# Will this change to a Trainium2 kernel pass its check?

The kernel runs 3 model parts in a row (opt350, modernb, gemma1b) on the 8 cores of one Trainium2 chip. It is written with Tile and Bass and kept as a source tree under src/, which a build step joins into one file. The check builds it, runs it in the instruction-level simulator with the race detector on, and compares the outputs with a reference. The source before the change passes.

## The change

~~~diff
--- a/src/common/lanes.py
+++ b/src/common/lanes.py
@@ -7,7 +7,7 @@
     time: float
 FLIGHT = 7
 FLIGHT_MAIN = 9
-FLIGHTS = {"o_mix0": 5.0, "o_gather0": 7.0, "o_mix1": 7.0, "o_ffn0": 7.0, "o_gather1": 8.0, "m_keys0": 9.0, "o_ffn1": 7.0, "m_ffnf": 6.0, "g_qkv": 6.0, "m_share": 6.0, "g_swap": 7.0}
+FLIGHTS = {"o_mix0": 5.0, "o_gather0": 7.0, "o_mix1": 7.0, "o_ffn0": 7.0, "o_gather1": 8.0, "m_keys0": 9.0, "o_ffn1": 7.0, "m_ffnf": 6.0, "g_qkv": 6.0, "m_share": 6.0, "g_swap": 6.0}
 SOON = -0.5
 WARM_MOST = 6
 LEAD = 1.5
@@ -48,7 +48,7 @@
                 if key in kw:
                     self.meter.arena.was_read(kw[key].tensor.name)
             if self.name != "gpsimd" and self.meter.section is None:
-                self.meter.last_made = made
+                self.meter.last_of[self.meter.arena.lane] = made
                 if self.name == "tensor":
                     self.meter.last_pe = made
             return made
@@ -58,7 +58,7 @@
         self.real, self.arena = nc, arena
         self.busy = dict.fromkeys(("tensor", "vector", "scalar", "gpsimd"), 0.0)
         self.engines = {name: Engine(self, name, getattr(nc, name)) for name in self.busy}
-        self.ready, self.last, self.last_pe, self.last_made, self.section = 0.0, None, None, None, None
+        self.ready, self.last, self.last_pe, self.last_of, self.section = 0.0, None, None, {}, None
     def __getattr__(self, name):
         return self.engines[name] if name in self.engines else getattr(self.real, name)
     def spend(self, engine, us):
--- a/src/common/stream.py
+++ b/src/common/stream.py
@@ -36,7 +36,7 @@
         arena = self.ctx.arena
         for name in self.behind.get(exchange, "").split():
             here, arena.now = arena.now, arena.phase_of[arena.bufs[name].born]
-            self.load(name, self.queue.pop(name)(), after=self.ctx.nc.last_made)
+            self.load(name, self.queue.pop(name)(), after=self.ctx.nc.last_of[arena.lane])
             arena.now = here
     def need(self, *names):
         assert not any(name in self.queue for name in names), f"{names} are needed before schedule.LOADS starts them"
--- a/src/gemma1b/attention.py
+++ b/src/gemma1b/attention.py
@@ -75,15 +75,5 @@
         if i % 6 == 5:
             yield FREE
     yield
-    m = A("g_m")
-    nc.vector.tensor_scalar(out=m[:], in0=out[:], scalar1=rec[:64], scalar2=None, op0=ALU.mult)
-    yield
-    ps = A.bank([128, 2, 64], BF16)
-    for c in range(2):
-        nc.tensor.transpose(ps[:, c], m[:, c * 128 : (c + 1) * 128], ctx.consts.ident[:64, :64])
-    yield
-    mixT = A.work("g_mixT", [128, HEADS, 2, SEQ], BF16, bufs=1)
-    nc.vector.tensor_copy(out=mixT[:], in_=ps[:].rearrange("p c (b j) -> p j c b", b=SEQ)[:, :HEADS])
-    ctx.g["mixT"] = mixT
-    yield
+    nc.vector.tensor_scalar(out=A("g_m")[:], in0=out[:], scalar1=rec[:64], scalar2=None, op0=ALU.mult)
 
--- a/src/gemma1b/ffn.py
+++ b/src/gemma1b/ffn.py
@@ -1,22 +1,29 @@
-from src.common.base import ALU, BF16
+from src.common.base import ACT, ALU, BF16
 from src.common.gelu import gelu_times, load_table
 from src.common.lanes import SENT
-from src.gemma1b.config import FC, FT, KC
+from src.gemma1b.config import FC, FT, HEADS, KC, SEQ, TOK
 from src.gemma1b.tiled import matmul_tiled, row_rstd, transposed, zero_bank
 def exchange_mix(ctx):
-    mixT, mixR = ctx.g["mixT"], ctx.arena("g_mixR")
-    stat = ctx.arena("g_mixS")
-    ctx.nc.real.gpsimd.memset(stat[:], 0.0)
+    m, mixR = ctx.arena("g_m"), ctx.arena("g_mixR")
+    for b in range(SEQ):
+        ctx.exchange.send("g_mix", mixR[32 * b : 32 * b + 32], m[32 * b : 32 * b + HEADS], gather="R j c -> S (R j) c")
+    ctx.exchange.arrive("g_mix")
+    ctx.nc.real.gpsimd.memset(ctx.arena("g_mixS")[:], 0.0)
     ctx.g["y"] = zero_bank(ctx)
-    ctx.exchange.send("g_mix", mixR[:].rearrange("p r k b -> p r (k b)"), mixT[:].rearrange("p j c b -> p (j c b)"), gather="R p f -> S p R f")
-    ctx.exchange.arrive("g_mix")
     yield SENT
 def project(ctx):
     yield ctx.stream.need("g_wo")
     nc, A = ctx.nc, ctx.arena
     mixR = A("g_mixR")
+    ps = A.bank([128, 2, 64], BF16)
+    for c in range(2):
+        nc.tensor.transpose(ps[:, c], mixR[:, c * 128 : (c + 1) * 128], ctx.consts.ident[:64, :64])
+    yield
     stat = A("g_mixS")
-    nc.vector.tensor_copy(out=stat[:, :, :16].rearrange("p k (r b) -> p k r b", b=2), in_=mixR[:].rearrange("p r k b -> p k r b"))
+    out = stat[:, :, :TOK].rearrange("p (j c) (r b) -> p c j r b", c=2, b=SEQ)
+    source = ps[:].rearrange("p c (b r j) -> p c j r b", b=SEQ, j=HEADS)
+    nc.vector.tensor_copy(out=out[:, 0], in_=source[:, 0])
+    nc.scalar.activation(out=out[:, 1], in_=source[:, 1], func=ACT.Copy)
     yield
     y, wo = ctx.g["y"], A("g_wo")
     matmul_tiled(ctx, y, lambda j, at, width: [(stat[:, k], wo[:, k, at : at + width]) for k in range(8)])
--- a/src/gemma1b/plan.py
+++ b/src/gemma1b/plan.py
@@ -14,7 +14,7 @@
     Buf("g_wgate", (128, KC, FH), BF16, "g_load_o", "g_up", over="g_k"),
     Buf("g_wo", (128, 8, D), BF16, "g_load_w", "g_proj"),
     Buf("g_wdown", (FC, 8, D), BF16, "g_load_d", "g_down", over="m_wq m_wk"),
-    Buf("g_wup", (128, KC, FH), BF16, "g_load_o", "g_up"),
+    Buf("g_wup", (128, KC, FH), BF16, "g_load_u", "g_up"),
     Buf("g_vectors", (6, 128), BF16, "o_load", "g_tables"),
     Buf("g_gain_rows", (4, D), BF16, "o_load", "g_tables"),
     Buf("g_p", (128, 1152), BF16, "g_scores", "g_mix"),
@@ -28,8 +28,8 @@
     Buf("g_vwide", (TOK, SEQ, 8, HD // 8), BF16, "g_in", "g_rope"),
     Buf("g_vn", (1, SEQ, HD), BF16, "g_in", "g_mix"),
     Buf("g_pT", (128, 9, 128), BF16, "g_mix", "g_mix"),
-    Buf("g_m", (64, HD), BF16, "g_mix", "g_mix"),
-    Buf("g_mixR", (128, 8, 8, 2), BF16, "switch", "g_proj"),
+    Buf("g_m", (64, HD), BF16, "g_mix", "g_swap"),
+    Buf("g_mixR", (64, HD), BF16, "switch", "g_proj"),
     Buf("g_mixS", (128, 8, 32), BF16, "g_swap", "g_proj"),
     Buf("g_gelu", (128, FT), F32, "g_up", "g_up"),
     Buf("g_hid", (128, FT), BF16, "g_up", "g_up"),
--- a/src/schedule.py
+++ b/src/schedule.py
@@ -31,7 +31,7 @@
     ("m_load_a", "o_proj0 o_gather0 o_ffn0", "o_xT1 gains0 windows o_qkv1 ropes o_attn1", ""),
     ("m_load_f g_load_k", "o_sum0 m_norm0 m_qkv0 m_keys0", "o_attn1b o_mix1 gains1 o_proj1 o_gather1", "g_tables"),
     ("g_load_w", "m_attnf m_projf m_ffnf m_sumf g_in", "o_ffn1 o_sum1", ""),
-    ("", "g_qkv g_rope", "room o_y00 switch", "g_keys"),
+    ("g_load_u", "g_qkv g_rope", "room o_y00 switch", "g_keys"),
     ("g_load_o", "g_scores g_mix", "m_norm1 m_qkv1 room2", ""),
     ("g_load_d", "g_swap g_proj", "m_keys1 o_y01", ""),
     ("", "g_up g_down g_out", "m_attn1 m_proj1 m_share m_ffn m_sum", "m_proj0"),
@@ -44,7 +44,7 @@
     "g_swap": "switch", "g_up": "m_qkv1", "m_attn1": "m_keys0", "m_proj0": "attended0",
     "m_share": "m_proj0",
 }
-FASTER = {"g_up": "m_attn1", "m_sum": "g_out", "o_sum0": "o_proj1"}
+FASTER = {"g_up": "m_attn1", "o_sum0": "o_proj1"}
 REQUIRES = {name: f"{NEEDS.get(name, '')} {FASTER.get(name, '')}" for name in {**NEEDS, **FASTER}}
 TURNS = {"o_ffn0": ("o_attn1b", "o_mix1")}
 LOADS = {
~~~

## Review

The change moves the transpose of the attention mix behind the exchange, gives g_wup a new load name, g_load_u, in the existing row of g_qkv, drops the m_sum entry of FASTER, and keys last_made by lane. The first question is how src/schedule.py lists phases, lanes, loads and required orders around g_load_u and g_swap.

~~~text
$ cat -n src/schedule.py | sed -n '1,80p'
1	from contextlib import ExitStack
2	from types import SimpleNamespace
3	from src.common.arena import Arena
4	from src.common.consts import Consts
5	from src.common.exchange import Exchange
6	from src.common.lanes import FLIGHTS, FREE, Lanes, Meter, ordered
7	from src.common.pipeline import Pipeline, Steps
8	from src.common.stream import Stream
9	from src.gemma1b import attention as g_attention
10	from src.gemma1b import ffn as g_ffn
11	from src.gemma1b import finish as g_finish
12	from src.gemma1b import load as g_load
13	from src.gemma1b import plan as g_plan
14	from src.gemma1b import qkv as g_qkv
15	from src.modernb import attention as m_attention
16	from src.modernb import ffn as m_ffn
17	from src.modernb import finish as m_finish
18	from src.modernb import keys as m_keys
19	from src.modernb import load as m_load
20	from src.modernb import plan as m_plan
21	from src.modernb import qkv as m_qkv
22	from src.modernb import tables as m_tables
23	from src.modernb.config import FAST, SET0, SET1
24	from src.opt350 import attention, ffn, finish, load, proj, qkv
25	from src.opt350 import plan as opt_plan
26	from src.opt350.config import BLOCKS
27	B0, B1 = BLOCKS
28	PHASES = [
29	    ("o_load", "", "", ""),
30	    ("", "", "o_qkv0 o_attn0", ""),
31	    ("m_load_a", "o_proj0 o_gather0 o_ffn0", "o_xT1 gains0 windows o_qkv1 ropes o_attn1", ""),
32	    ("m_load_f g_load_k", "o_sum0 m_norm0 m_qkv0 m_keys0", "o_attn1b o_mix1 gains1 o_proj1 o_gather1", "g_tables"),
33	    ("g_load_w", "m_attnf m_projf m_ffnf m_sumf g_in", "o_ffn1 o_sum1", ""),
34	    ("", "g_qkv g_rope", "room o_y00 switch", "g_keys"),
35	    ("g_load_o", "g_scores g_mix", "m_norm1 m_qkv1 room2", ""),
36	    ("g_load_d", "g_swap g_proj", "m_keys1 o_y01", ""),
37	    ("", "g_up g_down g_out", "m_attn1 m_proj1 m_share m_ffn m_sum", "m_proj0"),
38	    ("", "", "m_out", ""),
39	]
40	PHASE_OF = {name: i for i, row in enumerate(PHASES) for names in row for name in names.split()}
41	NEEDS = {
42	    "o_gather0": "gains0", "m_norm0": "windows ropes", "o_y00": "m_ffnf", "g_scores": "g_keys", "switch": "m_ffnf o_ffn1",
43	    "g_qkv": "g_tables switch", "g_keys": "m_keys0", "m_keys1": "switch g_keys",
44	    "g_swap": "switch", "g_up": "m_qkv1", "m_attn1": "m_keys0", "m_proj0": "attended0",
45	    "m_share": "m_proj0",
46	}
47	FASTER = {"g_up": "m_attn1", "m_sum": "g_out", "o_sum0": "o_proj1"}
48	REQUIRES = {name: f"{NEEDS.get(name, '')} {FASTER.get(name, '')}" for name in {**NEEDS, **FASTER}}
49	TURNS = {"o_ffn0": ("o_attn1b", "o_mix1")}
50	LOADS = {
51	    "o_x100": "m_wq m_wk", "o_mix1": "m_wv", "o_part0": "m_wo", "o_x111": "m_wgate m_wup m_wdown g_wqkv",
52	    "m_keys0": "g_k", "m_partf": "g_v g_wo", "m_keys1": "g_wgate g_wdown g_wup",
53	}
54	def stages(ctx):
55	    attend1, attend1b, attend1c = attention.in_parts(ctx, B1)
56	    return {
57	        "o_qkv0": lambda: [ctx.consts.products(), qkv.transpose_x(ctx, B0), ctx.consts.more_products(), qkv.qkv(ctx, B0, ctx.columns.turn)],
58	        "o_attn0": lambda: [attention.attend(ctx, B0.tiles), proj.exchange_mix(ctx, B0)],
59	        "gains0": lambda: [load.early_gains(ctx, B0)],
60	        "gains1": lambda: [load.early_gains(ctx, B1)],
61	        "o_xT1": lambda: [qkv.transpose_x(ctx, B1)],
62	        "windows": lambda: [m_tables.windows(ctx)],
63	        "ropes": lambda: [m_tables.ropes(ctx)],
64	        "g_tables": lambda: [g_load.constants(ctx)],
65	        "o_qkv1": lambda: [qkv.qkv(ctx, B1)],
66	        "o_proj0": lambda: [proj.project(ctx, B0)],
67	        "o_gather0": lambda: [proj.gather_x1(ctx, B0)],
68	        "o_ffn0": lambda: [ffn.up(ctx, B0), ffn.down(ctx, B0)],
69	        "o_attn1": lambda: [attend1()],
70	        "o_attn1b": lambda: [attend1b()],
71	        "o_sum0": lambda: [finish.gains(ctx, B0), finish.finish(ctx, B0)],
72	        "o_mix1": lambda: [attend1c(), proj.exchange_mix(ctx, B1)],
73	        "m_norm0": lambda: [m_keys.send_fast_rows(ctx), m_qkv.norm(ctx, SET0)],
74	        "m_qkv0": lambda: [m_qkv.qkv(ctx, SET0)],
75	        "m_keys0": lambda: [m_keys.exchange(ctx, SET0)],
76	        "o_proj1": lambda: [proj.project(ctx, B1)],
77	        "o_gather1": lambda: [proj.gather_x1(ctx, B1)],
78	        "m_attnf": lambda: [m_attention.attend_fast(ctx)],
79	        "m_projf": lambda: [m_ffn.project(ctx, FAST)],
80	        "m_ffnf": lambda: [m_ffn.fast_ffn(ctx)],
~~~

The phase table shows g_load_u would enter the row of g_qkv at line 34, one row before g_load_o, while the load entry of g_wup at line 52 stays behind m_keys1. The question here is how src/common/exchange.py sends and arrives, in particular how it treats many sends under one name.

~~~text
$ cat -n src/common/exchange.py | sed -n '1,80p'
1	from concourse import mybir
2	from concourse.libnrt import CoreAddress, get_dma_mask_from_physical, logical_to_physical_core_id
3	from src.common.base import CORES, GROUPS
4	CORES_OF_NODE = 128
5	class Exchange:
6	    def __init__(self, ctx, names, outs):
7	        self.tc, self.names, self.sent, self.stream = ctx.tc, names, {}, ctx.stream
8	        self.outs = outs
9	    def open(self, stack):
10	        outs = [out for out in self.outs]
11	        self.cc = stack.enter_context(self.tc.collective(replica_groups=GROUPS, shared_outs=outs, sems=len(self.names)))
12	        self.sems = dict(zip(self.names, self.cc.sems))
13	    def send(self, name, out, in_, *, gather=None, scatter=None, sizes=None):
14	        inc = self.cc.remote_dma_broadcast_einops(out, in_, remote_sem=self.sems[name], repeat=gather, rearrange=scatter, sizes=sizes)
15	        total, outs = self.sent.get(name, (0, []))
16	        self.sent[name] = (total + inc, outs + [out])
17	    def collect(self, name, parts):
18	        sem, tc = self.sems[name], self.tc
19	        for arm in tc.SwitchCoreId([mybir.EngineType.Pool], n=CORES_OF_NODE):
20	            rank = arm.logical % CORES
21	            root = logical_to_physical_core_id(arm.logical - rank, arm.node_id_4)
22	            to = CoreAddress.from_physical(root)
23	            mask = get_dma_mask_from_physical(arm.pa.phys, root)
24	            for slot, in_ in parts:
25	                self.cc.remote_dma(slot(rank), in_, remote_sem=sem, pid=to.pnc, routing_id=to.rid, dma_engine_mask=mask)
26	            if rank == 0:
27	                senders = (logical_to_physical_core_id(arm.logical + r, arm.node_id_4) for r in range(CORES))
28	                total = sum(get_dma_mask_from_physical(sender, root).bit_count() for sender in senders)
29	                self.cc.wait_inc(sem, total * len(parts), acquire=[slot(r) for slot, _ in parts for r in range(CORES)])
30	    def arrive(self, name):
31	        total, outs = self.sent.pop(name)
32	        self.cc.wait_inc(self.sems[name], total, acquire=outs)
33	        self.stream.sent(name)
~~~

Lines 13 to 33 of src/common/exchange.py showed that sends under one name add their increments and outs, and arrive passes the sum and all the outs to cc.wait_inc. The next question is how src/common/arena.py makes a buffer, which earlier holders it waits for, how banks rotate and what traced and was_read do.

~~~text
$ cat -n src/common/arena.py | sed -n '80,159p'
80	    def can_make(self, name):
81	        return all(self.bufs[q].dies in self.traced for q in self.before[name])
82	    def can_start(self, stage):
83	        return all(self.can_make(b.name) for b in self.bufs.values() if b.born == stage and b.name not in self.tiles)
84	    def blockers(self, stage):
85	        return {b.name: [q for q in self.before[b.name] if self.bufs[q].dies not in self.traced] for b in self.bufs.values() if b.born == stage and not self.can_make(b.name)}
86	    def open(self, stack):
87	        tc = self.tc
88	        self.pool = stack.enter_context(tc.tile_pool(name="plan", bufs=1))
89	        self.small = stack.enter_context(tc.tile_pool(name="work", bufs=2))
90	        self.banks = stack.enter_context(tc.tile_pool(name="banks", bufs=1, space=bass.MemoryType.PSUM))
91	    def __call__(self, name):
92	        b = self.bufs[name]
93	        lo, hi = self.phase_of[b.born], self.phase_of[b.dies]
94	        assert lo <= self.now <= hi, f"{name} lives in phases {lo}..{hi} ({b.born}..{b.dies}), used in {self.now}"
95	        if name not in self.tiles:
96	            busy = [q for q in self.before[name] if self.bufs[q].dies not in self.traced]
97	            assert not busy, f"{name} lies on bytes of {busy}, which are still in use"
98	            self.tiles[name] = self.pool.tile(list(b.shape), b.dtype, name=name, offset=self.offsets[name])
99	        return self.tiles[name]
100	    def slot(self, name):
101	        n = self.turns[name] = self.turns.get(name, -1) + 1
102	        t = self(name)
103	        return t[:, n % t.shape[1]]
104	    def work(self, name, shape, dtype, bufs=2):
105	        name = f"{name}_{self.lane}"
106	        return self.small.tile(list(shape), dtype, name=name, tag=name, bufs=bufs)
107	    def const(self, value):
108	        if value not in self.consts:
109	            t = self.consts[value] = self.small.tile([128, 1], F32, name=f"const{len(self.consts)}", bufs=1)
110	            self.tc.nc.gpsimd.memset(t[:], value)
111	        return self.consts[value]
112	    def bank(self, shape, dtype=F32, tag="any"):
113	        tag = {
114	            ("fast", "any"): "fast", ("fast", "mix"): "fast", ("fast", "x2"): "turn",
115	            ("main", "any"): "main", ("main", "x2"): "mix", ("side", "any"): "main", ("side", "x2"): "main",
116	        }.get((self.lane, tag), tag)
117	        if tag not in ("main", "borrowed"):
118	            at = {"fast": 4 + self.turns.get("fast", 0), "turn": 6, "mix": 7}[tag]
119	            if tag == "fast":
120	                self.turns["fast"] = 5 - at
121	            return self.bank_at(at, shape, dtype)
122	        return self.bank_at(self.take(1), shape, dtype)
123	    def next_bank(self, count=1):
124	        turns = [(self.bank_turn + k) % MAIN_BANKS for k in range(MAIN_BANKS)]
125	        free = lambda at: at % count == 0 and not {at, at + count - 1} & (self.unread | self.held)
126	        return next(filter(free, turns), None)
127	    def take(self, count):
128	        at = self.next_bank(count)
129	        assert at is not None, f"no bank is free: {self.unread} are not read yet, {self.held} are held"
130	        self.bank_turn = (at + count) % MAIN_BANKS
131	        self.unread |= {at, at + count - 1}
132	        self.bank_count[at] = count
133	        return at
134	    def idle_bank(self):
135	        at = self.next_bank()
136	        return None if at is None else self.bank_at(at, [128, BANK_F32], F32)
137	    def bank_pair(self):
138	        return self.bank_at(self.take(2), [128, 2 * BANK_F32], F32)
139	    def was_read(self, name):
140	        if name.startswith("bank"):
141	            at = int(name[4:].split("_")[0])
142	            self.unread -= {at, at + self.bank_count.get(at, 1) - 1}
143	    def hold(self, tile):
144	        self.held.add(int(tile[:].tensor.name[4:].split("_")[0]))
145	        return tile
146	    def free(self, tile):
147	        self.held.remove(int(tile[:].tensor.name[4:].split("_")[0]))
148	    def bank_at(self, at, shape, dtype):
149	        return self.banks.tile(list(shape), dtype, name=f"bank{at}", offset=at * BANK_F32 * 4)
~~~

The question here is how src/common/lanes.py records last_made, which the change keys by lane.

~~~text
$ cat -n src/common/lanes.py | sed -n '1,80p'
1	from dataclasses import dataclass
2	from concourse import mybir
3	FREE = "free"
4	SENT = "sent"
5	@dataclass(frozen=True)
6	class At:
7	    time: float
8	FLIGHT = 7
9	FLIGHT_MAIN = 9
10	FLIGHTS = {"o_mix0": 5.0, "o_gather0": 7.0, "o_mix1": 7.0, "o_ffn0": 7.0, "o_gather1": 8.0, "m_keys0": 9.0, "o_ffn1": 7.0, "m_ffnf": 6.0, "g_qkv": 6.0, "m_share": 6.0, "g_swap": 7.0}
11	SOON = -0.5
12	WARM_MOST = 6
13	LEAD = 1.5
14	HOP = 0.06
15	def columns(ap):
16	    n = 1
17	    for size in ap.shape[1:]:
18	        n *= size
19	    return n
20	def cost(engine, name, out, args, kw):
21	    n = columns(out)
22	    if engine == "tensor":
23	        n = max(64, out.shape[0] if name == "transpose" else n)
24	        tiles = 3 if kw.get("tile_position") is not None and kw["lhsT"].shape[1] <= 32 else 1
25	        return 0.02 + n * 0.52 / 1000 / tiles
26	    source = kw.get("in_", kw.get("in0"))
27	    narrow = source is not None and source.dtype == mybir.dt.bfloat16
28	    if engine == "vector":
29	        if name in ("tensor_reduce", "bn_stats"):
30	            n = columns(source)
31	        return 0.1 + n * (0.57 if name == "tensor_copy" and narrow else 1.06) / 1000
32	    if engine == "scalar":
33	        return (0.12 if narrow else 0.22) + n * 0.86 / 1000 + (0.09 if "accum_out" in kw else 0.0)
34	    return 0.1 + n * 2.4 / 1000
35	class Engine:
36	    SKIP = ("dma_start", "preload_act_table_set", "partition_id", "wait_ge")
37	    def __init__(self, meter, name, engine):
38	        self.meter, self.name, self.engine = meter, name, engine
39	    def __getattr__(self, name):
40	        call = getattr(self.engine, name)
41	        if name in self.SKIP or not callable(call):
42	            return call
43	        def counted(*args, **kw):
44	            out = kw["out"] if "out" in kw else args[0]
45	            self.meter.spend(self.name, cost(self.name, name, out, args, kw))
46	            made = call(*args, **kw)
47	            for key in ("in_", "in0", "in1"):
48	                if key in kw:
49	                    self.meter.arena.was_read(kw[key].tensor.name)
50	            if self.name != "gpsimd" and self.meter.section is None:
51	                self.meter.last_made = made
52	                if self.name == "tensor":
53	                    self.meter.last_pe = made
54	            return made
55	        return counted
56	class Meter:
57	    def __init__(self, nc, arena):
58	        self.real, self.arena = nc, arena
59	        self.busy = dict.fromkeys(("tensor", "vector", "scalar", "gpsimd"), 0.0)
60	        self.engines = {name: Engine(self, name, getattr(nc, name)) for name in self.busy}
61	        self.ready, self.last, self.last_pe, self.last_made, self.section = 0.0, None, None, None, None
62	    def __getattr__(self, name):
63	        return self.engines[name] if name in self.engines else getattr(self.real, name)
64	    def spend(self, engine, us):
65	        if self.last not in (None, engine):
66	            self.ready = max(self.ready, self.busy[self.last] + HOP)
67	        self.busy[engine] = max(self.busy[engine], self.ready) + us
68	        self.last = engine
69	    def lighter(self):
70	        return "vector" if self.busy["vector"] <= self.busy["scalar"] + 0.1 else "scalar"
71	class Lanes:
72	    def __init__(self, ctx):
73	        self.ctx, self.ready = ctx, {"fast": 0.0, "main": 0.0, "side": 0.0}
74	        self.ended = dict(self.ready)
75	    def at_least(self, time):
76	        busy = self.ctx.nc.busy
77	        for clock in (busy, self.ready):
78	            for name in clock:
79	                clock[name] = max(clock[name], time)
80	    def step(self, lane, stages):
~~~

The question here is how the rest of run in src/schedule.py drives the lanes to the end.

~~~text
$ cat -n src/schedule.py | sed -n '160,200p'
160	        ctx.exchange.open(ctx.collective)
161	        main = order(2)
162	        start, main = main[:2], main[2:]
163	        ctx.lanes.run({"fast": [], "main": start, "side": []}, REQUIRES)
164	        ctx.lanes.at_least(START)
165	        ctx.lanes.ready["fast"] = START + FLIGHTS["o_mix0"]
166	        ctx.lanes.run({"fast": order(1), "main": main, "side": order(3)}, REQUIRES, TURNS)
167	        assert not ctx.stream.queue, list(ctx.stream.queue)
168	def whole(make):
169	    for gen in make():
170	        yield from gen
~~~

The question here is what the old src/gemma1b/ffn.py does with y, mixS, mixR and the stream in exchange_mix, project, up and down.

~~~text
$ cat -n src/gemma1b/ffn.py | sed -n '1,80p'
1	from src.common.base import ALU, BF16
2	from src.common.gelu import gelu_times, load_table
3	from src.common.lanes import SENT
4	from src.gemma1b.config import FC, FT, KC
5	from src.gemma1b.tiled import matmul_tiled, row_rstd, transposed, zero_bank
6	def exchange_mix(ctx):
7	    mixT, mixR = ctx.g["mixT"], ctx.arena("g_mixR")
8	    stat = ctx.arena("g_mixS")
9	    ctx.nc.real.gpsimd.memset(stat[:], 0.0)
10	    ctx.g["y"] = zero_bank(ctx)
11	    ctx.exchange.send("g_mix", mixR[:].rearrange("p r k b -> p r (k b)"), mixT[:].rearrange("p j c b -> p (j c b)"), gather="R p f -> S p R f")
12	    ctx.exchange.arrive("g_mix")
13	    yield SENT
14	def project(ctx):
15	    yield ctx.stream.need("g_wo")
16	    nc, A = ctx.nc, ctx.arena
17	    mixR = A("g_mixR")
18	    stat = A("g_mixS")
19	    nc.vector.tensor_copy(out=stat[:, :, :16].rearrange("p k (r b) -> p k r b", b=2), in_=mixR[:].rearrange("p r k b -> p k r b"))
20	    yield
21	    y, wo = ctx.g["y"], A("g_wo")
22	    matmul_tiled(ctx, y, lambda j, at, width: [(stat[:, k], wo[:, k, at : at + width]) for k in range(8)])
23	    yield
24	    rstd = []
25	    yield from row_rstd(ctx, y[:], rstd)
26	    x4 = A("g_x4")
27	    nc.vector.scalar_tensor_tensor(out=y[:], in0=y[:], scalar=rstd[0], in1=ctx.g["g_a2"][:], op0=ALU.mult, op1=ALU.mult)
28	    nc.vector.tensor_tensor(out=x4[:], in0=y[:], in1=A("g_x")[:], op=ALU.add)
29	    yield
30	def up(ctx):
31	    yield ctx.stream.need("g_wgate", "g_wup")
32	    nc, A, x4, w = ctx.nc, ctx.arena, ctx.arena("g_x4"), [ctx.arena("g_wgate"), ctx.arena("g_wup")]
33	    rstd = []
34	    yield from row_rstd(ctx, x4[:], rstd)
35	    h, hT = A("g_h"), A("g_hT")
36	    nc.vector.scalar_tensor_tensor(out=h[:], in0=x4[:], scalar=rstd[0], in1=ctx.g["g_m"][:], op0=ALU.mult, op1=ALU.mult)
37	    yield
38	    yield from transposed(ctx, h, "g_hT")
39	    load_table(ctx)
40	    ps = A.bank([128, 2, FT])
41	    for n in range(2):
42	        for k in range(KC):
43	            for j in range(4):
44	                nc.tensor.matmul(out=ps[32 * j : 32 * j + 32, n], lhsT=hT[:, k], rhs=w[n][:, k, j * FT : (j + 1) * FT], start=k == 0, stop=k == KC - 1, tile_position=(0, 32 * j))
45	    g = A("g_gelu")
46	    hid = A("g_hid")
47	    gelu_times(ctx, hid[:], ps[:, 0], ps[:, 1], g[:])
48	    yield
49	    ctx.g["z"] = zero_bank(ctx)
50	    hidT = A("g_hidT")
51	    pst = A.bank([FC, 2, 128], BF16)
52	    for c in range(2):
53	        nc.tensor.transpose(pst[:, c], hid[:, c * FC : (c + 1) * FC], ctx.consts.ident[:])
54	    yield
55	    nc.vector.tensor_copy(out=hidT[:], in_=pst[:])
56	    yield
57	def down(ctx):
58	    yield ctx.stream.need("g_wdown")
59	    nc, A, w, hidT = ctx.nc, ctx.arena, ctx.arena("g_wdown"), ctx.arena("g_hidT")
60	    ps = ctx.g["z"]
61	    matmul_tiled(ctx, ps, lambda j, at, width: [(hidT[:, i % 2, 32 * (i // 2) : 32 * (i // 2) + 32], w[:, i, at : at + width]) for i in range(8)])
62	    yield
63	    nc.vector.tensor_copy(out=A("g_part")[:], in_=ps[:])
64	    yield
~~~

The question here is which row order of out the old src/gemma1b/attention.py produces in mix, since the new send slices rows 32 * b to 32 * b + HEADS.

~~~text
$ cat -n src/gemma1b/attention.py | sed -n '1,80p'
1	from src.common.base import ACT, ALU, AX, BF16, F32, MASKED
2	from src.common.lanes import FREE
3	from src.common.pe import copy
4	from src.gemma1b.config import CH, HD, HEADS, SEQ
5	HALF = 9
6	WIDTH = HALF * 128
7	def scores(ctx):
8	    nc, A, kT = ctx.nc, ctx.arena, ctx.arena("g_kT")
9	    qT, knT = ctx.g["qT"], ctx.g["kT"]
10	    banks = [(0, A.bank([128, 512])), (512, A.bank([128, 512])), (1024, A.hold(A.bank([128, WIDTH - 1024], tag="borrowed")))]
11	    nc.vector.memset(banks[2][1][64:], MASKED)
12	    for lo, out in banks:
13	        for c in range(2):
14	            for u in range(2):
15	                width = min(out.shape[1], (WIDTH if u == 0 else (CH - HALF) * 128) - lo)
16	                for b in range(SEQ):
17	                    rows = slice(64 * u + 32 * b, 64 * u + 32 * b + 32)
18	                    if width > 0:
19	                        rhs = kT[:, b, c, u * WIDTH + lo : u * WIDTH + lo + width]
20	                    else:
21	                        width, rhs = 0, knT[:, c, b : b + 1]
22	                    w = max(width, 1)
23	                    nc.tensor.matmul(out=out[rows, :w], lhsT=qT[:, c, b], rhs=rhs, start=c == 0, stop=c == 1, tile_position=(0, rows.start))
24	        yield FREE
25	    ctx.g["banks"] = banks
26	    yield
27	def fold(ctx, name, src, op):
28	    nc, A = ctx.nc, ctx.arena
29	    low = A.work(f"g_{name}_low", [64, 1], F32)
30	    nc.vector.tensor_copy(out=low[:], in_=src[64:])
31	    out = A.work(f"g_{name}_fold", [128, 1], F32)
32	    nc.vector.tensor_tensor(out=out[:64], in0=src[:64], in1=low[:], op=op)
33	    nc.vector.tensor_copy(out=out[64:], in_=out[:64])
34	    return out
35	def softmax(ctx):
36	    nc, A, p, banks = ctx.nc, ctx.arena, ctx.arena("g_p"), ctx.g["banks"]
37	    tops, sums = A.work("g_tops", [128, 3], F32), A.work("g_sums", [128, 3], F32)
38	    for i, (lo, s) in enumerate(banks):
39	        nc.vector.tensor_reduce(out=tops[:, i : i + 1], in_=s[:], axis=AX, op=ALU.max)
40	    top = A.work("g_top", [128, 1], F32)
41	    nc.vector.tensor_reduce(out=top[:], in_=tops[:], axis=AX, op=ALU.max, negate=True)
42	    top = fold(ctx, "top", top, ALU.min)
43	    yield
44	    for i, (lo, s) in enumerate(banks):
45	        nc.scalar.activation(out=p[:, lo : lo + s.shape[1]], in_=s[:], func=ACT.Exp, bias=top[:], scale=1.0, accum_out=sums[:, i : i + 1])
46	    A.free(banks[2][1])
47	    yield
48	    total = A.work("g_total", [128, 1], F32)
49	    nc.vector.tensor_reduce(out=total[:], in_=sums[:], axis=AX, op=ALU.add)
50	    total = fold(ctx, "total", total, ALU.add)
51	    rec = A.work("g_rec", [128, 1], F32)
52	    nc.vector.reciprocal(out=rec[:], in_=total[:])
53	    ctx.g["rec"] = rec
54	    yield FREE
55	def mix(ctx):
56	    yield ctx.stream.need("g_v")
57	    nc, A, p, v = ctx.nc, ctx.arena, ctx.arena("g_p"), ctx.arena("g_v")
58	    rec, vn = ctx.g["rec"], ctx.g["v"]
59	    pT = A("g_pT")
60	    for first, n in ((0, 5), (5, 4)):
61	        ps = A.bank([128, n, 128], BF16)
62	        for i in range(n):
63	            nc.tensor.transpose(ps[:, i], p[:, (first + i) * 128 : (first + i + 1) * 128], ctx.consts.ident[:])
64	        yield FREE
65	        copy(ctx, pT[:, first : first + n], ps[:])
66	    yield
67	    out = A.bank([64, HD])
68	    nc.vector.memset(out[:], 0.0)
69	    for i in range(CH + 1):
70	        u, c = divmod(i, HALF)
71	        for b in range(SEQ):
72	            rows, cols = slice(32 * b, 32 * b + HEADS), slice(64 * u + 32 * b, 64 * u + 32 * b + HEADS)
73	            lhsT, rhs = (pT[:, c, cols], v[:, b, i]) if i < CH else (pT[:1, c, cols], vn[:, b])
74	            nc.tensor.matmul(out=out[rows], lhsT=lhsT, rhs=rhs, start=i == 0, stop=i == CH, tile_position=(0, 32 * b))
75	        if i % 6 == 5:
76	            yield FREE
77	    yield
78	    m = A("g_m")
79	    nc.vector.tensor_scalar(out=m[:], in0=out[:], scalar1=rec[:64], scalar2=None, op0=ALU.mult)
80	    yield
~~~

Hazards so far: fast banks alternate between 4 and 5 (arena.py lines 118 to 121), so the new bank in project may push a later one onto y; the four-row partition gather; g_wup born earlier; last_of without a key; the lost m_sum order. Which banks do zero_bank, row_rstd and matmul_tiled take?

~~~text
$ cat -n src/gemma1b/tiled.py | sed -n '1,70p'
1	from src.common.base import ACT, BF16, F32
2	from src.common.norms import rsqrt
3	from src.gemma1b.config import D, EPS, SPLIT, WIDE
4	def row_rstd(ctx, src, out):
5	    nc, A = ctx.nc, ctx.arena
6	    junk = A("g_junk")
7	    part = A.work("g_ss", [128, 1], F32)
8	    nc.scalar.activation(out=junk[:], in_=src, func=ACT.Square, accum_out=part[:])
9	    yield
10	    ps = A.bank([128, 1])
11	    nc.tensor.matmul(out=ps[:], lhsT=ctx.consts.same[32][:], rhs=part[:], start=True, stop=True)
12	    yield
13	    out.append(rsqrt(nc, A, ps[:], 128, EPS, scale=1.0 / D))
14	    yield
15	def transposed(ctx, h, name):
16	    nc, A = ctx.nc, ctx.arena
17	    hT = A(name)
18	    ps = A.bank([128, 3, 128], BF16)
19	    for c in range(3):
20	        nc.tensor.transpose(ps[:, c], h[:, c * 128 : (c + 1) * 128], ctx.consts.ident[:])
21	    yield
22	    nc.vector.tensor_copy(out=hT[:, 0:3], in_=ps[:, :, 0:32])
23	    rest = ps[:, 0:2, 32:128].rearrange("p c (j t) -> p j c t", t=32)
24	    nc.scalar.activation(out=hT[:, 3:9].rearrange("p (j c) t -> p j c t", c=2), in_=rest, func=ACT.Copy)
25	    yield
26	def zero_bank(ctx, shape=(128, WIDE)):
27	    ps = ctx.arena.bank(list(shape))
28	    ctx.nc.vector.memset(ps[:], 0.0)
29	    return ps
30	def matmul_tiled(ctx, ps, pairs_of):
31	    todo = [pairs_of(j, at, width) for j, (at, width) in enumerate(SPLIT)]
32	    n = len(todo[0])
33	    for i in range(n):
34	        for j, (_, width) in enumerate(SPLIT):
35	            lhsT, rhs = todo[j][i]
36	            out = ps[32 * j : 32 * j + lhsT_cols(lhsT), :width]
37	            ctx.nc.tensor.matmul(out=out, lhsT=lhsT, rhs=rhs, start=i == 0, stop=i == n - 1, tile_position=(0, 32 * j))
38	def lhsT_cols(ap):
39	    n = 1
40	    for size in ap.shape[1:]:
41	        n *= size
42	    return n
~~~

The lines of tiled.py answer it: zero_bank (27) and row_rstd (10) call arena.bank with the default tag, and matmul_tiled takes none. For last_of, the question here is whether project in src/opt350/proj.py, on the fast lane, has recorded an instruction outside a section before o_x100 arrives, so that last_of has the key fast.

~~~text
$ cat -n src/opt350/proj.py | sed -n '1,42p'
1	from src.common.base import ALU
2	from src.common.lanes import FREE, SENT
3	from src.common.tiled import accumulate_tiled, normalize, row_stats, transpose_rows
4	from src.opt350.config import EPS, KC
5	from src.opt350.load import row_step
6	def exchange_mix(ctx, b):
7	    out, in_ = ctx.arena(f"o_mixR{b.i}")[:], ctx.arena("o_mixT")[:, b.cols]
8	    ctx.exchange.send(f"o_mix{b.i}", out, in_, scatter="R p (S t) -> S p R t", sizes=dict(S=8))
9	    ctx.exchange.arrive(f"o_mix{b.i}")
10	    yield SENT if b.i else FREE
11	def project(ctx, b):
12	    yield ctx.stream.need("o_wo")
13	    nc, A, consts, rows, i = ctx.nc, ctx.arena, ctx.consts, b.rows, b.i
14	    wo, mixR, x = A("o_wo"), A(f"o_mixR{i}"), A(f"o_xown{i}")
15	    y = A.bank([128, rows.width])
16	    held = b.i == 1 and A.hold(y)
17	    steps = [lambda j: (consts.ident[:, rows.part(j)], x[:]), row_step(ctx, b, "b_o")]
18	    steps += [lambda j, r=r: (mixR[:, r], wo[:, r, rows.cols(j)]) for r in range(KC)]
19	    accumulate_tiled(nc, rows, y, steps)
20	    A.traced.add(f"projected{i}")
21	    yield
22	    stats = []
23	    yield from row_stats(ctx, [(slice(0, 128), y[:])], b.own, EPS, stats)
24	    hat = A(f"o_hat{i}")
25	    normalize(nc, hat[:], y[:], *stats)
26	    held and A.free(held)
27	    yield
28	    ps = transpose_rows(ctx, hat, rows.chunks)
29	    yield
30	    t, x1T, n = A(f"o_x1Tg{i}"), A(f"o_x1T{i}"), rows.chunks // len(b.pieces)
31	    source = ps[:].rearrange("p c (j t) -> p j c t", t=b.own)
32	    for at, (name, piece) in enumerate(b.pieces.items()):
33	        c, shape = slice(at * n, at * n + n), [128, rows.ranges, n, b.own]
34	        cols = lambda name: ctx.columns(name).rearrange("p (j c) -> p j c", c=rows.chunks)[:, :, c].unsqueeze(3).to_broadcast(shape)
35	        view = lambda x: x[:, piece].rearrange("p (j c) t -> p j c t", c=n)
36	        nc.vector.tensor_tensor(out=view(t), in0=source[:, :, c], in1=cols("opt350_g_a"), op=ALU.mult)
37	        nc.vector.tensor_tensor(out=view(x1T), in0=view(t), in1=cols("opt350_b_a"), op=ALU.add)
38	        ctx.exchange.send(f"o_x1{i}{at}", A(name)[:], x1T[:, piece], gather="R p k t -> S p R k t")
39	        ctx.exchange.arrive(f"o_x1{i}{at}")
40	    yield
41	def gather_x1(ctx, b):
42	    keep_x1(ctx, b)
~~~

The printed lines show, on the fast lane, the bank order zero_bank at ffn.py line 10, the new bank in project, then tiled.py line 10: y on bank X, the transpose on Y, row_rstd on X again, so y is overlaid while live. Where do docs state what a tile with an offset over another does?

~~~text
$ grep -rnE 'offset=|overlap.*(tile|release)|releas|stale|older tile|tile slots?' docs
(library or docs, not printed)
~~~

The grep in docs pointed to docs/trainium-docs/programming-models/02-tile.md line 48 for tiles with offsets that may overlap. The question here is what the page says when an earlier overlaid tile is used again after the later tile was written.

~~~text
$ cat -n docs/trainium-docs/programming-models/02-tile.md | sed -n '44,68p'
(library or docs, not printed)
~~~

The printed lines show which calls take banks in ffn.py and tiled.py, but not rsqrt. The question here is whether rsqrt in src/common/norms.py, which row_rstd calls, takes a bank or touches other tiles before y is read again.

~~~text
$ cat -n src/common/norms.py | sed -n '1,40p'
1	from src.common.base import ACT, F32
2	def rsqrt(nc, arena, src, rows, eps, scale=1.0, n=1):
3	    rstd = arena.work(f"rstd{n}", [128, n], F32)
4	    nc.scalar.activation(out=rstd[:rows], in_=src, func=ACT.Ln, bias=arena.const(eps)[:rows], scale=scale)
5	    nc.scalar.activation(out=rstd[:rows], in_=rstd[:rows], func=ACT.Exp, scale=-0.5)
6	    return rstd[:rows]
~~~

The bank overlay on y is closed as firing; the SBUF plan stays open. The question for this run is whether the build stops on the cycle that the overlay makes.

## Verdict

1. The change moves the transpose of m from mix into project, so its PSUM bank is now taken after y = zero_bank (ffn.py line 10).
2. Fast-lane banks taken with the default tag alternate between 4 and 5 (arena.py lines 114 to 121). Before, y took X and row_rstd (tiled.py line 10) took the other bank Y, so y survived. Now y takes X, the transpose Y, and row_rstd X again.
3. y is still needed: the scalar_tensor_tensor at ffn.py line 27 reads y with rstd, which comes from that row_rstd bank through tiled.py lines 11 to 13. norms.py takes no bank.
4. Where tiles placed with offset= share bytes, Tile holds back a tile's first write until the last use of the tiles already written there (02-tile.md line 48). The row_rstd matmul waits for lines 27 and 28; line 27 waits for rstd, which waits for the matmul. This is a cycle, so the build likely stops.
5. Row order agrees: mixR row 32b+4r+j matches the (b r j) view and stat keeps k=(j c), token=(r b). Sends under one name add their increments (exchange.py lines 14 to 16).
6. last_of: project in opt350 issues instructions outside a section, likely setting the fast key before o_x100 arrives.
7. Open: g_wup lives one phase longer; the row gather's encoding and the dropped m_sum order were not fully traced. All weigh less than step 4.

Forecast: deadlock.

## The check

~~~text
tile_stack_opt350_modernb_gemma1b.py: 39 modules, 2019 lines
E   concourse.bass_interp.DeadlockException: Deadlock detected!
E   Tile bank4_2749 (needed by I-2750, InstMatmult from src/common/lanes.py:46) is waiting for a slot of tag 'offset=8192 bytes=2048 bufs=1 align_bytes=32' of pool 'banks' (bufs=1); all of that tag's slots are held by bank4_2593.
E   If the tiles on a line above must be live at the same time, raise bufs= for their tag or give some of them another tag.
E   If tiles on the same bytes must be live at the same time, give one of them other bytes, for example with offset= or a larger ring window.
Core 0 deadlocked waiting for tile slot bank4_2749 (space=PSUM, bytes=262144, tag=Some("offset=8192 bytes=2048 bufs=1 align_bytes=32_banks_101")) in I-2750
(cores stuck: [0]; every core's waits and its program are in check.log)
1 failed
~~~

## Finding the cause

The check stopped in the build: bank4_2749, needed by matmul I-2750, waits for a slot that bank4_2593 holds. The question is which lines of check.log name bank4_2593 and I-2750.

~~~text
$ grep -rnE 'bank4_2593|bank4_2749|I-2750' check.log
2:Core 0, ins I-2752, InstActivation from src/common/lanes.py:46 deadlocked waiting for instruction I-2750, InstMatmult from src/common/lanes.py:46 to complete in instruction I-2752
7:Core 0, ins I-2760, InstMatmult from src/common/lanes.py:46 deadlocked waiting for instruction I-2750, InstMatmult from src/common/lanes.py:46 to start in instruction I-2760
177:Core 0, ins I-2855, InstMatmult from src/common/lanes.py:46 deadlocked waiting for instruction I-2750, InstMatmult from src/common/lanes.py:46 to start in instruction I-2855
181:Core 0, ins I-2856, InstMatmult from src/common/lanes.py:46 deadlocked waiting for instruction I-2750, InstMatmult from src/common/lanes.py:46 to start in instruction I-2856
185:Core 0, ins I-2857, InstMatmult from src/common/lanes.py:46 deadlocked waiting for instruction I-2750, InstMatmult from src/common/lanes.py:46 to start in instruction I-2857
189:Core 0, ins I-2858, InstTensorCopy from src/common/lanes.py:46 deadlocked waiting for instruction I-2750, InstMatmult from src/common/lanes.py:46 to start in instruction I-2858
195:Core 0, ins I-2859, InstActivation from src/common/lanes.py:46 deadlocked waiting for instruction I-2750, InstMatmult from src/common/lanes.py:46 to start in instruction I-2859
1612:Core 0, ins I-3974, BassTilePoolBoundary (release boundary of pool banks) from src/main.py:9 deadlocked waiting for instruction I-2750, InstMatmult from src/common/lanes.py:46 to complete in instruction I-3974
1772:Core 0, ins I-3975, BassTilePoolBoundary (release boundary of pool work) from src/main.py:9 deadlocked waiting for instruction I-2750, InstMatmult from src/common/lanes.py:46 to complete in instruction I-3975
2938:Core 0, ins I-4387, BassTileRelease from test_sim_stack_opt350_modernb_gemma1b.py::865 deadlocked waiting for instruction I-2750, InstMatmult from src/common/lanes.py:46 to complete in instruction I-4387
3418:Core 0, ins I-4780, BassTileRelease from test_sim_stack_opt350_modernb_gemma1b.py::865 deadlocked waiting for instruction I-2750, InstMatmult from src/common/lanes.py:46 to complete in instruction I-4780
4446:Core 0 deadlocked waiting for tile slot bank4_2749 (space=PSUM, bytes=262144, tag=Some("offset=8192 bytes=2048 bufs=1 align_bytes=32_banks_101")) in instruction I-2750
7401:E   Tile bank4_2749 (needed by I-2750, InstMatmult from src/common/lanes.py:46) is waiting for a slot of tag 'offset=8192 bytes=2048 bufs=1 align_bytes=32' of pool 'banks' (bufs=1); all of that tag's slots are held by bank4_2593.
~~~

The build stopped on bank 4 held by bank4_2593. The question is what the changed src/gemma1b/ffn.py holds line by line, so that the bank order of y, the transpose and row_rstd can be corrected with the smallest patch.

~~~text
$ cat -n src/gemma1b/ffn.py | sed -n '1,40p'
1	from src.common.base import ACT, ALU, BF16
2	from src.common.gelu import gelu_times, load_table
3	from src.common.lanes import SENT
4	from src.gemma1b.config import FC, FT, HEADS, KC, SEQ, TOK
5	from src.gemma1b.tiled import matmul_tiled, row_rstd, transposed, zero_bank
6	def exchange_mix(ctx):
7	    m, mixR = ctx.arena("g_m"), ctx.arena("g_mixR")
8	    for b in range(SEQ):
9	        ctx.exchange.send("g_mix", mixR[32 * b : 32 * b + 32], m[32 * b : 32 * b + HEADS], gather="R j c -> S (R j) c")
10	    ctx.exchange.arrive("g_mix")
11	    ctx.nc.real.gpsimd.memset(ctx.arena("g_mixS")[:], 0.0)
12	    ctx.g["y"] = zero_bank(ctx)
13	    yield SENT
14	def project(ctx):
15	    yield ctx.stream.need("g_wo")
16	    nc, A = ctx.nc, ctx.arena
17	    mixR = A("g_mixR")
18	    ps = A.bank([128, 2, 64], BF16)
19	    for c in range(2):
20	        nc.tensor.transpose(ps[:, c], mixR[:, c * 128 : (c + 1) * 128], ctx.consts.ident[:64, :64])
21	    yield
22	    stat = A("g_mixS")
23	    out = stat[:, :, :TOK].rearrange("p (j c) (r b) -> p c j r b", c=2, b=SEQ)
24	    source = ps[:].rearrange("p c (b r j) -> p c j r b", b=SEQ, j=HEADS)
25	    nc.vector.tensor_copy(out=out[:, 0], in_=source[:, 0])
26	    nc.scalar.activation(out=out[:, 1], in_=source[:, 1], func=ACT.Copy)
27	    yield
28	    y, wo = ctx.g["y"], A("g_wo")
29	    matmul_tiled(ctx, y, lambda j, at, width: [(stat[:, k], wo[:, k, at : at + width]) for k in range(8)])
30	    yield
31	    rstd = []
32	    yield from row_rstd(ctx, y[:], rstd)
33	    x4 = A("g_x4")
34	    nc.vector.scalar_tensor_tensor(out=y[:], in0=y[:], scalar=rstd[0], in1=ctx.g["g_a2"][:], op0=ALU.mult, op1=ALU.mult)
35	    nc.vector.tensor_tensor(out=x4[:], in0=y[:], in1=A("g_x")[:], op=ALU.add)
36	    yield
37	def up(ctx):
38	    yield ctx.stream.need("g_wgate", "g_wup")
39	    nc, A, x4, w = ctx.nc, ctx.arena, ctx.arena("g_x4"), [ctx.arena("g_wgate"), ctx.arena("g_wup")]
40	    rstd = []
~~~

Input g_ss_fast_2747 of I-2750 matches the part tile of row_rstd (tiled.py line 7), and bank4_2593 holds the slot. The question is which instructions of check.log write or read bank4_2593, so that it can be identified as y.

~~~text
$ grep -rnE '^.{0,6}I-[0-9]+: .*bank4_2593|^.{0,6}I-(2594|2746): ' check.log
(nothing)
~~~

The changed ffn.py shows y at line 12, the transpose bank at line 18 and row_rstd at line 32. The question is where bank5 tiles appear among the blocked instructions of check.log with the numbers 25xx to 27xx, to see which bank the transpose took.

~~~text
$ grep -rnE 'sym_ap\(bank[45]_2[5-7][0-9][0-9]\)' check.log
(not printed)
~~~

The log did not show the accessors of bank4_2593 or the bank of the transpose; it lists I-2750 with output bank4_2749 and input g_ss_fast_2747, which is the part tile of row_rstd. The question for this run is whether taking the transpose bank before y removes the cycle.

The message names matmul I-2750, which needs bank4_2749 while bank4_2593 holds bank 4. Its input g_ss_fast_2747 identifies the matmul of row_rstd (tiled.py lines 10 and 11); the holder is likely y. With the default tag the fast lane alternates banks 4 and 5 (arena.py lines 114 to 121). In the changed ffn.py, y takes one bank at line 12, the transpose takes the other at line 18, and row_rstd, called at line 32, takes the bank of y again. Line 34 still reads y with rstd, which comes from that matmul, so the matmul waits for a later use that waits for the matmul. The trigger is line 18: before the change the transpose bank was taken in mix, ahead of y.

~~~diff
--- a/src/gemma1b/ffn.py
+++ b/src/gemma1b/ffn.py
@@ -9,13 +9,14 @@
         ctx.exchange.send("g_mix", mixR[32 * b : 32 * b + 32], m[32 * b : 32 * b + HEADS], gather="R j c -> S (R j) c")
     ctx.exchange.arrive("g_mix")
     ctx.nc.real.gpsimd.memset(ctx.arena("g_mixS")[:], 0.0)
+    ctx.g["mix_bank"] = ctx.arena.bank([128, 2, 64], BF16)
     ctx.g["y"] = zero_bank(ctx)
     yield SENT
 def project(ctx):
     yield ctx.stream.need("g_wo")
     nc, A = ctx.nc, ctx.arena
     mixR = A("g_mixR")
-    ps = A.bank([128, 2, 64], BF16)
+    ps = ctx.g["mix_bank"]
     for c in range(2):
         nc.tensor.transpose(ps[:, c], mixR[:, c * 128 : (c + 1) * 128], ctx.consts.ident[:64, :64])
     yield
~~~

The transpose takes its bank before y, so row_rstd lands on the bank of the transpose, whose last reads come before the matmuls into y. The cycle on y should disappear and the build likely completes; the 8-core run likely passes, with the order of the remote rows and the dropped m_sum entry as remaining risks.

~~~text
tile_stack_opt350_modernb_gemma1b.py: 39 modules, 2020 lines
Relative error of output 0 in the simulator: 4.241e-03
Relative error of output 1 in the simulator: 6.567e-03
Relative error of output 2 in the simulator: 9.398e-03
1 passed
~~~

The fix was run again with one part left out at a time (lines of the changed kernel):
- src/gemma1b/ffn.py:12: needed; without it: E   KeyError: 'mix_bank'
- src/gemma1b/ffn.py:18: needed; without it: E   concourse.bass_interp.DeadlockException: Deadlock detected!

## Why

On the fast lane, `arena.bank` with the default tag alternates between banks 4 and 5 (`src/common/arena.py`, lines 114 to 121). In the changed `src/gemma1b/ffn.py`, `y` took one bank, the transpose in `project` the other, and `row_rstd` the bank of `y` again. The `row_rstd` matmul waited for the last use of `y`, while the scaling of `y` (line 34) needed `rstd` from that matmul. The build stopped at matmul I-2750, which needed `bank4_2749` while `bank4_2593` held the slot. That `bank4_2593` is `y` follows from the bank order. With the transpose on a bank taken before `y` the check passed; with that use left out at line 18 a deadlock came back.

In these runs, a transpose on a bank taken between `y` and the bank of `row_rstd` failed; one on a bank taken before `y` held.

Read before the verdict: src/schedule.py:1-80, src/common/exchange.py:1-80, src/common/arena.py:80-159, src/common/lanes.py:1-80, src/schedule.py:160-200, src/gemma1b/ffn.py:1-80, src/gemma1b/attention.py:1-80, src/gemma1b/tiled.py:1-70, src/opt350/proj.py:1-42, docs/trainium-docs/programming-models/02-tile.md:44-68, src/common/norms.py:1-40.
